# Will this change to a Trainium2 kernel pass its check?

The kernel runs 3 model parts in a row (switch, bloom560, glmedge) on the 8 cores of one Trainium2 chip. It is written with Tile and Bass and kept as a source tree under src/, which a build step joins into one file. The check builds it, runs it in the instruction-level simulator with the race detector on, and compares the outputs with a reference. The source before the change passes.

## The change

~~~diff
--- a/src/schedule.py
+++ b/src/schedule.py
@@ -37,21 +37,21 @@
     t, b, g = env.t, env.b, env.g
     env.enter("sw.norm")
     sw_inputs.load_tokens(env, t)
-    sw_inputs.load_attention(env, t)
     env.find_core()
     env.consts.first()
     sw_inputs.load_tables(env, t)
     sw_inputs.load_own(env, t)
     late = env.vec.load(LATE, "v_late_rows")
     env.w.open("start")
-    sw_qkv.norm(env, t)
     sw_qkv.gained_weights(env, t)
+    projection = sw_qkv.Projection(env, t)
+    sw_qkv.norm(env, t, projection.half)
     env.consts.rest()
     sw_attend.prepare(env, t)
     bl_inputs.clear_folded(env, b)
     bl_inputs.load_folded(env, b)
     env.enter("sw.qkv")
-    sw_qkv.project(env, t)
+    projection.queries()
     gl_inputs.load_small(env, g)
     bl_inputs.alibi(env, b)
     env.enter("sw.attn")
--- a/src/switch/inputs.py
+++ b/src/switch/inputs.py
@@ -9,18 +9,16 @@
     Load("sw_down", "experts", matrix("switch_w_down", 0), 3, (6, 12)),
 ]
 def load_tokens(env, t):
-    nc = env.nc
-    x = env.ins["switch_x"][:, :].rearrange("(n p) d -> p n d", p=P)
-    t["x"] = env.sb("sw_x")
-    for i in range(0, 8, 2):
-        nc.sync.dma_start(out=t["x"][:, i:i + 2, :], in_=x[:, i:i + 2, :])
-def load_attention(env, t):
-    t["g_a"] = env.sb("sw_ga")
-    with env.nc.allow_non_contiguous_dma("a gain, six numbers a partition"):
-        env.nc.scalar.dma_start(out=t["g_a"][:], in_=env.ins["switch_g_a"][:].rearrange("(p k) -> p k", p=P))
-    for name in "qkv":
-        raw = t["raw_" + name] = env.sb("sw_raw_w")
-        env.w.group([raw], [(raw[:], env.ins["switch_w_" + name][:, :].rearrange("(p k) c -> p k c", p=P))])
+    nc, x = env.nc, env.ins["switch_x"][:, :].rearrange("(n p) d -> p n d", p=P)
+    t["x"], t["g_a"] = env.sb("sw_x"), env.sb("sw_ga")
+    with nc.allow_non_contiguous_dma("a gain, six numbers a partition"):
+        nc.scalar.dma_start(out=t["g_a"][:], in_=env.ins["switch_g_a"][:].rearrange("(p k) -> p k", p=P))
+    for what in (0, 2, "q", "k", 4, 6, "v"):
+        if isinstance(what, int):
+            nc.sync.dma_start(out=t["x"][:, what:what + 2, :], in_=x[:, what:what + 2, :])
+        else:
+            raw = t["raw_" + what] = env.sb("sw_raw_w")
+            env.w.group([raw], [(raw[:], env.ins["switch_w_" + what][:, :].rearrange("(p k) c -> p k c", p=P))])
 def load_tables(env, t):
     nc, ins = env.nc, env.ins
     t["bias_a"], t["bias_b"] = env.sb("sw_bias_a"), env.sb("sw_bias_b")
--- a/src/switch/plan.py
+++ b/src/switch/plan.py
@@ -5,8 +5,8 @@
     Slot("sw_x", (8, D), "sw.norm", "sw.norm"),
     Slot("sw_sq", (D,), "sw.norm", "sw.norm", bufs=2),
     Slot("sw_ss", (2,), "sw.norm", "sw.norm", "f32", bufs=4),
-    Slot("sw_xs", (D,), "sw.norm", "sw.norm", bufs=3),
-    Slot("sw_ht", (KD, 1024), "sw.norm", "sw.attn"),
+    Slot("sw_xs", (D,), "sw.norm", "sw.norm", bufs=4),
+    *(Slot(f"sw_ht{n}", (KD, 512), "sw.norm", "sw.attn") for n in range(2)),
     Slot("sw_raw_w", (KD, 192), "sw.norm", "sw.qkv", bufs=3),
     Slot("sw_ga", (KD,), "sw.norm", "sw.norm"),
     Slot("sw_wq", (KD, 128), "sw.norm", "sw.qkv"),
@@ -14,9 +14,9 @@
     Slot("sw_wv", (KD, 128), "sw.norm", "sw.attn"),
     Slot("sw_bias_a", (BIAS_A,), "sw.norm", "sw.attn"),
     Slot("sw_bias_b", (BIAS_B,), "sw.norm", "sw.attn"),
-    Slot("sw_q", (1024,), "sw.qkv", "sw.attn"),
-    Slot("sw_qb", (512,), "sw.qkv", "sw.attn"),
-    *(Slot(f"sw_k{n}", (512,), "sw.qkv", "sw.attn") for n in range(2)),
+    Slot("sw_q", (1024,), "sw.norm", "sw.attn"),
+    Slot("sw_qb", (512,), "sw.norm", "sw.attn"),
+    *(Slot(f"sw_k{n}", (512,), "sw.norm", "sw.attn") for n in range(2)),
     Slot("sw_v", (8, 128), "sw.attn", "sw.attn"),
     Slot("sw_mix_t", (8, 128), "sw.norm", "sw.proj"),
     Slot("sw_mix_in", (8, 128), "sw.norm", "sw.proj"),
--- a/src/switch/qkv.py
+++ b/src/switch/qkv.py
@@ -4,9 +4,9 @@
 from src.common.norms import inverse_root, sum_squares
 from src.common.transpose import transpose_blocks
 from src.switch.config import D, EPS, KD
-def norm(env, t):
+def norm(env, t, project):
     nc = env.nc
-    t["ht"] = env.sb("sw_ht")
+    t["ht"] = [env.sb(f"sw_ht{n}") for n in range(2)]
     scales, scaled, flipped = {}, {}, {}
     def squares(g):
         ss = scales[g] = env.sb("sw_ss")
@@ -23,12 +23,12 @@
             flipped[g, i] = transpose_blocks(env, "low" if i else "mid", scaled.pop((g, i)), KD, step=KD)
     def copy(g):
         for i in (0, 1):
-            at = slice((2 * g + i) * P, (2 * g + i + 1) * P)
-            evacuate(env, t["ht"][:, :, at], flipped.pop((g, i))[:], "act" if i == 0 else "dve")
-    for g in range(6):
-        for back, stage in ((0, squares), (1, scale), (1, flip), (2, copy)):
-            if 0 <= g - back < 4:
-                stage(g - back)
+            at = slice((2 * (g % 2) + i) * P, (2 * (g % 2) + i + 1) * P)
+            evacuate(env, t["ht"][g // 2][:, :, at], flipped.pop((g, i))[:], "act" if i == 0 else "dve")
+    for stage, g in ((squares, 0), (squares, 1), (scale, 0), (flip, 0), (scale, 1), (flip, 1), (copy, 0), (copy, 1),
+                     (project, 0), (squares, 2), (squares, 3), (scale, 2), (flip, 2), (scale, 3), (flip, 3), (copy, 2),
+                     (copy, 3), (project, 1)):
+        stage(g)
 def gained_weights(env, t):
     nc = env.nc
     for name in "qkv":
@@ -39,25 +39,28 @@
         nc.gpsimd.tensor_tensor(out=w[:, :, 64:128], in0=raw[:, :, 128:192], in1=ga, op=ALU.mult)
 def backwards(ap):
     return ap.rearrange("p (n t) -> p n t", t=P)[:, :, ::-1]
-def project(env, t):
-    ht = t["ht"]
-    t["q"], t["qb"], t["k"] = env.sb("sw_q"), env.sb("sw_qb"), [env.sb(f"sw_k{n}") for n in range(2)]
-    ps = {name: env.ps("wide", [P, 1024], F32) for name in "qk"}
-    for n in range(2):
-        part = slice(n * 512, (n + 1) * 512)
+class Projection:
+    def __init__(self, env, t):
+        self.env, self.t = env, t
+        t["q"], t["qb"], t["k"] = env.sb("sw_q"), env.sb("sw_qb"), [env.sb(f"sw_k{n}") for n in range(2)]
+        self.ps = {name: env.ps("wide", [P, 1024], F32) for name in "qk"}
+    def half(self, n):
+        env, t, part = self.env, self.t, slice(n * 512, (n + 1) * 512)
         for name in "qk":
-            accumulate(env, ps[name][:, part], ((t["w" + name][:, k, :], ht[:, k, part]) for k in range(KD)))
-        evacuate(env, t["k"][n][:], ps["k"][:, part], "act")
-    tiles = ps["q"][:].rearrange("p (n t) -> p n t", t=P)
-    evacuate(env, backwards(t["q"][0:64, :]), tiles[0:64], "dve", scale=0.125)
-    evacuate(env, backwards(t["qb"][64:128, :]), tiles[64:128, bass.ds(env.half * 4, 4), :], "dve", scale=0.125)
+            accumulate(env, self.ps[name][:, part], ((t["w" + name][:, k, :], t["ht"][n][:, k, :]) for k in range(KD)))
+        evacuate(env, t["k"][n][:], self.ps["k"][:, part], "act")
+    def queries(self):
+        env, t = self.env, self.t
+        tiles = self.ps["q"][:].rearrange("p (n t) -> p n t", t=P)
+        evacuate(env, backwards(t["q"][0:64, :]), tiles[0:64], "dve", scale=0.125)
+        evacuate(env, backwards(t["qb"][64:128, :]), tiles[64:128, bass.ds(env.half * 4, 4), :], "dve", scale=0.125)
 def values(env, t):
     ht, banks = t["ht"], {}
     def product(n):
         banks[n] = env.ps("mid", [P, 4, P], F32)
         for j in range(4):
-            at = slice((4 * n + j) * P, (4 * n + j + 1) * P)
-            accumulate(env, banks[n][:, j, :], ((ht[:, k, at], t["wv"][:, k, :]) for k in range(KD)))
+            at = slice(j * P, (j + 1) * P)
+            accumulate(env, banks[n][:, j, :], ((ht[n][:, k, at], t["wv"][:, k, :]) for k in range(KD)))
     def copy(n):
         evacuate(env, t["v"][:, 4 * n:4 * n + 4, :], banks[n][:], "dve")
     return two_turns(product, copy)
~~~

## Review

The change splits sw_ht into two tiles, widens slots sw_q, sw_qb and sw_k back to sw.norm, and reorders loads. Which files does the source tree hold?

~~~text
$ wc -l src/*
    1 src/NAME
   32 src/bloom/attend.py
   11 src/bloom/config.py
   57 src/bloom/inputs.py
   73 src/bloom/mlp.py
   49 src/bloom/norm.py
   41 src/bloom/plan.py
   25 src/bloom/project.py
   51 src/bloom/qkv.py
  206 src/build.py
   64 src/common/arena.py
  108 src/common/attention.py
   40 src/common/consts.py
   36 src/common/env.py
   91 src/common/exchange.py
   15 src/common/kinds.py
   32 src/common/linear.py
   17 src/common/norms.py
    5 src/common/order.py
   68 src/common/pipe.py
   29 src/common/plan.py
   18 src/common/routes.py
   43 src/common/stream.py
    7 src/common/transpose.py
   29 src/common/vectors.py
    9 src/glm/config.py
   18 src/glm/down.py
   14 src/glm/fold.py
   35 src/glm/hidden.py
   10 src/glm/inputs.py
   16 src/glm/output.py
   21 src/glm/plan.py
   14 src/glm/prep.py
   15 src/main.py
  108 src/schedule.py
   33 src/switch/attend.py
   17 src/switch/combine.py
   14 src/switch/config.py
   73 src/switch/experts.py
   43 src/switch/inputs.py
   55 src/switch/plan.py
   21 src/switch/project.py
   63 src/switch/qkv.py
   53 src/switch/route.py
 1780 total
~~~

The tree lists 43 source files plus src/NAME, with src/schedule.py at 108 lines and src/common/arena.py at 64. How does src/schedule.py order the stages around env.enter and the projection?

~~~text
$ cat -n src/schedule.py | sed -n '1,80p'
1	from src.bloom import attend as bl_attend
2	from src.bloom import inputs as bl_inputs
3	from src.bloom import mlp as bl_mlp
4	from src.bloom import norm as bl_norm
5	from src.bloom import project as bl_project
6	from src.bloom import qkv as bl_qkv
7	from src.bloom.plan import BL_SLOTS
8	from src.common.env import Env
9	from src.common.linear import keep_warm
10	from src.common.plan import COMMON_SLOTS, attention_slots
11	from src.common.vectors import LATE
12	from src.glm import down as gl_down
13	from src.glm import hidden as gl_hidden
14	from src.glm import inputs as gl_inputs
15	from src.glm import output as gl_output
16	from src.glm import prep as gl_prep
17	from src.glm.plan import GL_SLOTS
18	from src.switch import attend as sw_attend
19	from src.switch import combine as sw_combine
20	from src.switch import experts as sw_experts
21	from src.switch import inputs as sw_inputs
22	from src.switch import project as sw_project
23	from src.switch import qkv as sw_qkv
24	from src.switch import route as sw_route
25	from src.switch.plan import SW_SLOTS
26	ORDER = ["sw.norm", "sw.qkv", "sw.attn", "sw.proj", "sw.combine", "bl.norm", "bl.qkv", "bl.attn", "bl.proj", "bl.up",
27	         "bl.down", "gl.prep", "gl.hidden", "gl.down", "gl.out"]
28	def run(tc, ins, outs):
29	    slots = COMMON_SLOTS + SW_SLOTS + BL_SLOTS + GL_SLOTS + attention_slots("sw") + attention_slots("bl")
30	    env = Env(tc, ins, outs, slots, ORDER, sw_inputs.SW_LOADS + bl_inputs.BL_LOADS + gl_inputs.GL_LOADS)
31	    with tc.manual_schedule():
32	        switch(env)
33	        bloom(env)
34	        glm(env)
35	    env.close()
36	def switch(env):
37	    t, b, g = env.t, env.b, env.g
38	    env.enter("sw.norm")
39	    sw_inputs.load_tokens(env, t)
40	    sw_inputs.load_attention(env, t)
41	    env.find_core()
42	    env.consts.first()
43	    sw_inputs.load_tables(env, t)
44	    sw_inputs.load_own(env, t)
45	    late = env.vec.load(LATE, "v_late_rows")
46	    env.w.open("start")
47	    sw_qkv.norm(env, t)
48	    sw_qkv.gained_weights(env, t)
49	    env.consts.rest()
50	    sw_attend.prepare(env, t)
51	    bl_inputs.clear_folded(env, b)
52	    bl_inputs.load_folded(env, b)
53	    env.enter("sw.qkv")
54	    sw_qkv.project(env, t)
55	    gl_inputs.load_small(env, g)
56	    bl_inputs.alibi(env, b)
57	    env.enter("sw.attn")
58	    t["v"] = env.sb("sw_v")
59	    sw_attend.attend(env, t, sw_qkv.values(env, t))
60	    sw_attend.swap(env, t)
61	    env.enter("sw.proj")
62	    env.vec.turn(LATE, late, "v_late")
63	    sw_route.busiest(env, t)
64	    sw_route.setup(env, t)
65	    keep_warm(env, 8)
66	    sw_project.project_out(env, t)
67	    first = sw_experts.one_round(env, t, meanwhile=lambda: while_tokens_travel(env))
68	    env.enter("sw.combine")
69	    sw_combine.more_rounds(env, t)
70	    bl_qkv.open_share(env, b)
71	    sw_combine.output(env, t, first, bl_norm.watch_first(env, t))
72	def while_tokens_travel(env):
73	    sw_route.turn_pickers(env, env.t)
74	    keep_warm(env, 10)
75	    bl_inputs.fold(env, env.b)
76	def bloom(env):
77	    t, b = env.t, env.b
78	    env.enter("bl.norm")
79	    bl_norm.first_norm(env, t, b)
80	    bl_qkv.share(env, b)
~~~

How does src/common/arena.py place slots?

~~~text
$ cat -n src/common/arena.py | sed -n '1,64p'
1	from dataclasses import dataclass
2	from math import prod
3	from concourse import mybir
4	from src.common.kinds import BF16, F32, P
5	SBUF_BYTES = 212_863 // 32 * 32
6	SIZE = {"bf16": 2, "f32": 4, "i32": 4}
7	BANKS = {"wide": (0, 2, 2), "mid": (4, 1, 2), "low": (6, 1, 2)}
8	BANK_BYTES = 2048
9	@dataclass
10	class Slot:
11	    name: str
12	    shape: tuple
13	    first: str
14	    last: str
15	    dtype: str = "bf16"
16	    bufs: int = 1
17	    parts: int = P
18	    @property
19	    def bytes(self):
20	        return -(-prod(self.shape) * SIZE[self.dtype] // 32) * 32
21	def place(slots, order):
22	    at = {stage: i for i, stage in enumerate(order)}
23	    spans = {s.name: (at[s.first], at[s.last]) for s in slots}
24	    assert len(spans) == len(slots), "two slots have one name"
25	    placed, offsets = [], {}
26	    for s in sorted(slots, key=lambda s: (spans[s.name][0] - spans[s.name][1], -s.bytes * s.bufs)):
27	        a, b = spans[s.name]
28	        taken = sorted((o, o + n) for o, n, c, d in placed if c <= b and a <= d)
29	        off = 0
30	        for lo, hi in taken:
31	            if off + s.bytes * s.bufs <= lo:
32	                break
33	            off = max(off, hi)
34	        assert off + s.bytes * s.bufs <= SBUF_BYTES, f"{s.name}: {off} + {s.bytes * s.bufs} bytes do not fit"
35	        placed.append((off, s.bytes * s.bufs, a, b))
36	        offsets[s.name] = off
37	    return offsets
38	class Arena:
39	    def __init__(self, env, slots, order):
40	        self.slots = {s.name: s for s in slots}
41	        self.offsets = place(slots, order)
42	        self.types = {"bf16": BF16, "f32": F32, "i32": mybir.dt.int32}
43	        self.pool = env.stack.enter_context(env.tc.tile_pool(name="arena", bufs=1))
44	        self.banks = env.stack.enter_context(env.tc.psum_pool(name="banks", bufs=1))
45	        self.order, self.now, self.count = list(order), 0, 0
46	    def enter(self, stage):
47	        self.now += 1
48	        assert self.order[self.now - 1] == stage, f"stage {stage} is out of order"
49	    def sbuf(self, name):
50	        s = self.slots[name]
51	        now = self.order[self.now - 1]
52	        live = self.order[self.order.index(s.first):self.order.index(s.last) + 1]
53	        assert now in live, f"{name} lives in {live}, not in {now}"
54	        self.count += 1
55	        return self.pool.tile(
56	            [s.parts, *s.shape], self.types[s.dtype], name=f"{name}_{self.count}", tag=name, bufs=s.bufs,
57	            offset=self.offsets[name])
58	    def psum(self, name, shape, dtype):
59	        first, banks, bufs = BANKS[name]
60	        self.count += 1
61	        assert prod(shape[1:]) * (4 if dtype == F32 else 2) <= banks * BANK_BYTES
62	        return self.banks.tile(
63	            shape, dtype, name=f"{name}_{self.count}", tag=name, bufs=bufs, offset=first * BANK_BYTES,
64	            padded_shape=[P, banks * BANK_BYTES // (4 if dtype == F32 else 2)] if len(shape) == 2 else None)
~~~

The arena places slots by stage interval, so neighbours may share bytes, and the wide PSUM tag has two buffers of two banks. Hazards so far: wide buffers held longer, and bytes of widened slots. How do norm and project use them in src/switch/qkv.py?

~~~text
$ cat -n src/switch/qkv.py | sed -n '1,63p'
1	import concourse.bass as bass
2	from src.common.kinds import ALU, F32, P, bcast
3	from src.common.linear import accumulate, evacuate, two_turns
4	from src.common.norms import inverse_root, sum_squares
5	from src.common.transpose import transpose_blocks
6	from src.switch.config import D, EPS, KD
7	def norm(env, t):
8	    nc = env.nc
9	    t["ht"] = env.sb("sw_ht")
10	    scales, scaled, flipped = {}, {}, {}
11	    def squares(g):
12	        ss = scales[g] = env.sb("sw_ss")
13	        for i in (0, 1):
14	            sum_squares(env, ss[:, i:i + 1], t["x"][:, 2 * g + i, :], env.sb("sw_sq")[:], on="act" if i else "dve")
15	        inverse_root(env, ss[:], ss[:], 1.0 / D, EPS)
16	    def scale(g):
17	        for i in (0, 1):
18	            xs = scaled[g, i] = env.sb("sw_xs")
19	            nc.vector.tensor_scalar(out=xs[:], in0=t["x"][:, 2 * g + i, :], scalar1=scales[g][:, i:i + 1],
20	                                    scalar2=None, op0=ALU.mult)
21	    def flip(g):
22	        for i in (0, 1):
23	            flipped[g, i] = transpose_blocks(env, "low" if i else "mid", scaled.pop((g, i)), KD, step=KD)
24	    def copy(g):
25	        for i in (0, 1):
26	            at = slice((2 * g + i) * P, (2 * g + i + 1) * P)
27	            evacuate(env, t["ht"][:, :, at], flipped.pop((g, i))[:], "act" if i == 0 else "dve")
28	    for g in range(6):
29	        for back, stage in ((0, squares), (1, scale), (1, flip), (2, copy)):
30	            if 0 <= g - back < 4:
31	                stage(g - back)
32	def gained_weights(env, t):
33	    nc = env.nc
34	    for name in "qkv":
35	        raw = t["raw_" + name]
36	        w = t["w" + name] = env.sb("sw_w" + name)
37	        ga = bcast(t["g_a"][:], 64)
38	        nc.gpsimd.tensor_tensor(out=w[:, :, 0:64], in0=raw[:, :, bass.ds(env.half * 64, 64)], in1=ga, op=ALU.mult)
39	        nc.gpsimd.tensor_tensor(out=w[:, :, 64:128], in0=raw[:, :, 128:192], in1=ga, op=ALU.mult)
40	def backwards(ap):
41	    return ap.rearrange("p (n t) -> p n t", t=P)[:, :, ::-1]
42	def project(env, t):
43	    ht = t["ht"]
44	    t["q"], t["qb"], t["k"] = env.sb("sw_q"), env.sb("sw_qb"), [env.sb(f"sw_k{n}") for n in range(2)]
45	    ps = {name: env.ps("wide", [P, 1024], F32) for name in "qk"}
46	    for n in range(2):
47	        part = slice(n * 512, (n + 1) * 512)
48	        for name in "qk":
49	            accumulate(env, ps[name][:, part], ((t["w" + name][:, k, :], ht[:, k, part]) for k in range(KD)))
50	        evacuate(env, t["k"][n][:], ps["k"][:, part], "act")
51	    tiles = ps["q"][:].rearrange("p (n t) -> p n t", t=P)
52	    evacuate(env, backwards(t["q"][0:64, :]), tiles[0:64], "dve", scale=0.125)
53	    evacuate(env, backwards(t["qb"][64:128, :]), tiles[64:128, bass.ds(env.half * 4, 4), :], "dve", scale=0.125)
54	def values(env, t):
55	    ht, banks = t["ht"], {}
56	    def product(n):
57	        banks[n] = env.ps("mid", [P, 4, P], F32)
58	        for j in range(4):
59	            at = slice((4 * n + j) * P, (4 * n + j + 1) * P)
60	            accumulate(env, banks[n][:, j, :], ((ht[:, k, at], t["wv"][:, k, :]) for k in range(KD)))
61	    def copy(n):
62	        evacuate(env, t["v"][:, 4 * n:4 * n + 4, :], banks[n][:], "dve")
63	    return two_turns(product, copy)
~~~

The arena gives each tag its own buffer count and offset, and asserts that every stage interval fits in SBUF. Which intervals do the other slots of src/switch/plan.py have?

~~~text
$ cat -n src/switch/plan.py | sed -n '1,55p'
1	from src.common.arena import Slot
2	from src.switch.config import BIAS_A, BIAS_B, D, EXPERTS, F, KD, KF, SLOTS, STACK
3	SLOT_COLS = EXPERTS * SLOTS
4	SW_SLOTS = [
5	    Slot("sw_x", (8, D), "sw.norm", "sw.norm"),
6	    Slot("sw_sq", (D,), "sw.norm", "sw.norm", bufs=2),
7	    Slot("sw_ss", (2,), "sw.norm", "sw.norm", "f32", bufs=4),
8	    Slot("sw_xs", (D,), "sw.norm", "sw.norm", bufs=3),
9	    Slot("sw_ht", (KD, 1024), "sw.norm", "sw.attn"),
10	    Slot("sw_raw_w", (KD, 192), "sw.norm", "sw.qkv", bufs=3),
11	    Slot("sw_ga", (KD,), "sw.norm", "sw.norm"),
12	    Slot("sw_wq", (KD, 128), "sw.norm", "sw.qkv"),
13	    Slot("sw_wk", (KD, 128), "sw.norm", "sw.qkv"),
14	    Slot("sw_wv", (KD, 128), "sw.norm", "sw.attn"),
15	    Slot("sw_bias_a", (BIAS_A,), "sw.norm", "sw.attn"),
16	    Slot("sw_bias_b", (BIAS_B,), "sw.norm", "sw.attn"),
17	    Slot("sw_q", (1024,), "sw.qkv", "sw.attn"),
18	    Slot("sw_qb", (512,), "sw.qkv", "sw.attn"),
19	    *(Slot(f"sw_k{n}", (512,), "sw.qkv", "sw.attn") for n in range(2)),
20	    Slot("sw_v", (8, 128), "sw.attn", "sw.attn"),
21	    Slot("sw_mix_t", (8, 128), "sw.norm", "sw.proj"),
22	    Slot("sw_mix_in", (8, 128), "sw.norm", "sw.proj"),
23	    Slot("sw_wo", (8, D), "sw.norm", "sw.proj"),
24	    Slot("sw_own", (D,), "sw.norm", "sw.proj"),
25	    Slot("sw_gm", (D,), "sw.norm", "sw.proj"),
26	    Slot("sw_x2", (D,), "sw.proj", "sw.combine", "f32"),
27	    Slot("sw_sq2", (D // 2,), "sw.proj", "sw.proj", bufs=2),
28	    Slot("sw_sums", (2,), "sw.proj", "sw.proj", "f32"),
29	    Slot("sw_ss2", (1,), "sw.proj", "sw.proj", "f32"),
30	    Slot("sw_h2", (D,), "sw.proj", "sw.combine"),
31	    Slot("sw_gates", (8, EXPERTS), "sw.norm", "sw.combine"),
32	    Slot("sw_gown", (EXPERTS,), "sw.norm", "sw.combine"),
33	    Slot("sw_each", (EXPERTS,), "sw.proj", "sw.combine"),
34	    Slot("sw_by_core", (16,), "sw.proj", "sw.combine"),
35	    Slot("sw_mask", (8, EXPERTS), "sw.proj", "sw.combine"),
36	    Slot("sw_mown", (EXPERTS,), "sw.proj", "sw.combine"),
37	    Slot("sw_most", (2,), "sw.proj", "sw.combine", "f32"),
38	    Slot("sw_rounds", (1,), "sw.proj", "sw.combine", "i32"),
39	    Slot("sw_pos", (EXPERTS,), "sw.proj", "sw.combine", "f32"),
40	    Slot("sw_pick", (SLOT_COLS,), "sw.proj", "sw.combine"),
41	    Slot("sw_gpick", (STACK, 128), "sw.proj", "sw.combine"),
42	    Slot("sw_gpick_t", (STACK, 128), "sw.proj", "sw.combine"),
43	    Slot("sw_gpick_t_more", (STACK, 128), "sw.combine", "sw.combine"),
44	    Slot("sw_out", (8, KD * SLOTS), "sw.proj", "sw.combine"),
45	    Slot("sw_in", (8, KD * SLOTS), "sw.proj", "sw.combine"),
46	    Slot("sw_gate", (KD, F), "sw.norm", "sw.combine"),
47	    Slot("sw_up", (KD, F), "sw.norm", "sw.combine"),
48	    Slot("sw_down", (KF, D), "sw.norm", "sw.combine"),
49	    Slot("sw_hid", (KF, SLOT_COLS), "sw.proj", "sw.combine"),
50	    Slot("sw_act", (SLOT_COLS,), "sw.proj", "sw.combine", "f32", bufs=4),
51	    *(Slot(f"sw_back{j}", (D,), "sw.proj", "sw.combine") for j in range(STACK)),
52	    *(Slot(f"sw_home{j}", (D,), "sw.proj", "sw.combine") for j in range(STACK)),
53	    *(Slot(f"sw_home_more{j}", (D,), "sw.combine", "sw.combine") for j in range(STACK)),
54	    Slot("sw_y0", (D,), "sw.combine", "gl.prep"),
55	]
~~~

The change moves the q and k weight loads between token loads in src/switch/inputs.py, while the v load still follows them all. They go through env.w.group, which is likely the stream of src/common/stream.py. Which queue does a group take?

~~~text
$ cat -n src/common/stream.py | sed -n '1,43p'
1	from dataclasses import dataclass
2	from typing import Callable
3	from src.common.kinds import P, rows
4	from src.common.order import after
5	RING = 6
6	@dataclass
7	class Load:
8	    slot: str
9	    window: str
10	    source: Callable
11	    step: int
12	    part: tuple = (0, None)
13	def matrix(name, tile=None):
14	    def source(env):
15	        w = env.ins[name]
16	        w = w[:, :] if tile is None else w[tile, :, :]
17	        return w.rearrange("(k p) c -> p k c", p=P)
18	    return source
19	def on_all_partitions(name, width):
20	    return lambda env: rows(env.ins[name], 0, [[0, P], [width, 1], [1, width]])
21	class Stream:
22	    def __init__(self, env, loads):
23	        self.env, self.loads, self.tiles, self.turn = env, loads, {}, 0
24	        self.sems = [env.tc.alloc_semaphore(f"stream{i}") for i in range(RING)]
25	    def group(self, tiles, dmas, behind=None):
26	        sem = self.sems[self.turn % RING]
27	        self.turn += 1
28	        with self.env.tc.tile_critical(name="loads", done={(sem, 16 * len(dmas)): tiles}) as section:
29	            for dst, src in dmas:
30	                self.env.nc.sync.dma_start(out=dst, in_=src).then_inc(sem, 16)
31	        if behind is not None:
32	            after(self.env, section, behind)
33	    def open(self, window, behind=None):
34	        for load in self.loads:
35	            if load.window == window:
36	                src = load.source(self.env)
37	                if load.slot not in self.tiles:
38	                    self.tiles[load.slot] = self.env.sb(load.slot)
39	                dst, (first, last) = self.tiles[load.slot], load.part
40	                steps = [slice(k, k + load.step) for k in range(first, last or src.shape[1], load.step)]
41	                self.group([dst], [(dst[:, k, :], src[:, k, :]) for k in steps], behind)
42	    def __getitem__(self, slot):
43	        return self.tiles[slot]
~~~

Open hazards: bytes after slots move, and the third wide tile before the q and k banks are read. Which lines of src/bloom hold Slot intervals, or sizes?

~~~text
$ grep -rnE 'Slot\(|attention_slots|^[A-Z_, ]+ = ' src/bloom
src/bloom/config.py:1:D = 1024
src/bloom/config.py:2:KD = D // 128
src/bloom/config.py:3:NEW = 768
src/bloom/config.py:4:KQ = NEW // 128
src/bloom/config.py:5:TAIL = (D - NEW) // KQ
src/bloom/config.py:6:F = 4096
src/bloom/config.py:7:FH = F // 2
src/bloom/config.py:8:KF = FH // 128
src/bloom/config.py:9:EPS = 1e-5
src/bloom/config.py:10:SPAN = 1024
src/bloom/config.py:11:MASKED = -1.0e30
src/bloom/inputs.py:5:BL_LOADS = [
src/bloom/mlp.py:8:RING = ["mid", "low", "mid", "low"]
src/bloom/plan.py:3:BL_SLOTS = [
src/bloom/plan.py:4:    Slot("bl_wq", (KQ, 128), "sw.norm", "bl.qkv"),
src/bloom/plan.py:5:    Slot("bl_wk", (KQ, 128), "sw.norm", "bl.qkv"),
src/bloom/plan.py:6:    Slot("bl_wv", (KQ, 128), "sw.norm", "bl.attn"),
src/bloom/plan.py:7:    Slot("bl_tail", (3, KQ, 128), "sw.norm", "sw.proj"),
src/bloom/plan.py:8:    Slot("bl_ga", (2, KQ), "sw.norm", "sw.proj"),
src/bloom/plan.py:9:    Slot("bl_ba", (2, KQ), "sw.norm", "sw.proj"),
src/bloom/plan.py:10:    Slot("bl_wo", (8, D), "sw.proj", "bl.proj"),
src/bloom/plan.py:11:    Slot("bl_up", (KD, FH), "sw.proj", "bl.up"),
src/bloom/plan.py:12:    Slot("bl_down", (KF, D), "bl.qkv", "bl.down"),
src/bloom/plan.py:13:    Slot("bl_fold", (2, KQ, 128), "sw.proj", "sw.proj", "f32"),
src/bloom/plan.py:14:    Slot("bl_bq", (1,), "sw.proj", "bl.attn", "f32"),
src/bloom/plan.py:15:    Slot("bl_bk", (1,), "sw.proj", "bl.attn", "f32"),
src/bloom/plan.py:16:    Slot("bl_bv", (1,), "sw.proj", "bl.attn", "f32"),
src/bloom/plan.py:17:    Slot("bl_slope_raw", (2,), "sw.qkv", "bl.attn"),
src/bloom/plan.py:18:    Slot("bl_slope", (2,), "sw.qkv", "bl.attn", "f32"),
src/bloom/plan.py:19:    Slot("bl_gap_raw", (SPAN,), "sw.qkv", "sw.attn", "i32"),
src/bloom/plan.py:20:    Slot("bl_bias", (2, SPAN), "sw.qkv", "bl.attn", "f32"),
src/bloom/plan.py:21:    Slot("bl_bo", (1, D), "bl.qkv", "bl.proj"),
src/bloom/plan.py:22:    Slot("bl_bdown", (1, D), "bl.qkv", "bl.down"),
src/bloom/plan.py:23:    Slot("bl_x", (D,), "bl.qkv", "bl.proj", "f32"),
src/bloom/plan.py:24:    Slot("bl_stats", (4, 6), "sw.combine", "bl.proj", "f32"),
src/bloom/plan.py:25:    Slot("bl_agg", (2,), "sw.combine", "bl.proj", "f32"),
src/bloom/plan.py:26:    Slot("bl_rstd", (1,), "sw.combine", "bl.proj", "f32"),
src/bloom/plan.py:27:    Slot("bl_xh", (D,), "bl.norm", "bl.proj"),
src/bloom/plan.py:28:    Slot("bl_ht", (KQ, 128), "bl.norm", "bl.qkv"),
src/bloom/plan.py:29:    *(Slot(f"bl_hall{part}", (8, k, 128), "sw.proj", "bl.attn") for part, k in enumerate((1, 2, 3))),
(53 lines in all)
~~~

The arena lines gave wide two buffers, and mid and low two each, so any wide allocation between the first and last use of the q and k banks counts. Which lines of src/ take a PSUM tile?

~~~text
$ grep -rnE '\.ps\(|transpose_blocks\(|\.psum\(|keep_warm\(|halves\(' src
src/bloom/norm.py:31:    flipped = [transpose_blocks(env, bank, xh[:, k:NEW], KQ // 2, step=KQ) for bank, k in (("mid", 0), ("low", KQ // 2))]
src/bloom/norm.py:45:        flipped = transpose_blocks(env, bank, xh[:, part], KD // 2)
src/bloom/inputs.py:33:    ps = env.ps("low", [P, 4], F32)
src/bloom/project.py:19:    halves(env, D, product, residual)
src/bloom/qkv.py:15:        self.ps = {name: env.ps("wide", [P, 1024], F32) for name in "qk"}
src/bloom/qkv.py:16:        self.vs = [env.ps("mid", [P, 4, P], F32) for _ in range(2)]
src/switch/experts.py:11:        ps = env.ps("low" if k == 2 else "mid", [P, 2, COLS], F32)
src/switch/experts.py:61:    halves(env, D, product, add)
src/switch/route.py:10:    ps = env.ps("low", [P, EXPERTS], F32)
src/switch/route.py:15:    row = env.ps("low", [P, P], F32)
src/switch/route.py:25:    ps = env.ps("low", [P, EXPERTS], F32)
src/switch/route.py:41:    flipped = env.ps("low", [P, STACK, P], BF16)
src/switch/project.py:15:    halves(env, D, product, residual)
src/switch/qkv.py:23:            flipped[g, i] = transpose_blocks(env, "low" if i else "mid", scaled.pop((g, i)), KD, step=KD)
src/switch/qkv.py:45:    ps = {name: env.ps("wide", [P, 1024], F32) for name in "qk"}
src/switch/qkv.py:57:        banks[n] = env.ps("mid", [P, 4, P], F32)
src/schedule.py:65:    keep_warm(env, 8)
src/schedule.py:74:    keep_warm(env, 10)
src/schedule.py:81:    keep_warm(env, 22)
src/schedule.py:89:    keep_warm(env, 12)
src/schedule.py:102:    keep_warm(env, 20)
src/common/transpose.py:2:def transpose_blocks(env, bank, x, n, step=1):
src/common/transpose.py:3:    out = env.ps(bank, [P, n, P], BF16)
src/common/pipe.py:15:        self.banks = [env.ps(slot, [P, 512], F32) for slot in slots]
src/common/vectors.py:20:        ps = env.ps("low", [P, P], BF16)
src/common/env.py:34:        return self.arena.psum(name, shape, dtype)
src/common/linear.py:7:def keep_warm(env, turns, bank="mid"):
src/common/linear.py:8:    ps = env.ps(bank, [P, 512], F32)
src/common/linear.py:11:def halves(env, width, product, each):
src/common/linear.py:13:        ps = env.ps("low" if n else "mid", [P, width // 2], F32)
src/common/attention.py:26:        ps = self.s_ps[i] = self.env.ps("wide", [P, 1024], F32)
src/common/attention.py:46:        ps = self.t_ps[i] = self.env.ps("mid", [P, 8, P], BF16)
src/common/attention.py:63:            step.out = self.env.ps("low", [P, len(step.units), HEAD], F32)
src/common/attention.py:80:            self.bank = self.env.ps("low", [P, 4, P], F32)
src/glm/down.py:11:        ps = env.ps("low" if n % 2 else "mid", [P, 512], F32)
src/glm/output.py:12:    keep_warm(env, 12, "wide")
src/glm/output.py:13:    ps = env.ps("low", [P, OUT], F32)
src/glm/hidden.py:8:    scale, ps = env.sb("gl_scale"), env.ps("wide", [P, 1], F32)
src/glm/hidden.py:15:    ps = {(name, n): env.ps("low" if n else "mid", [P, HALF], F32) for n in range(2) for name in ("gate", "up")}
src/glm/hidden.py:34:    flipped = transpose_blocks(env, "wide", g["hid"][:, n * HALF:(n + 1) * HALF], KF // 2)
~~~

The arena asserts that slots of one stage fit, and common slots share that space. Which slots and intervals does src/common/plan.py add?

~~~text
$ cat -n src/common/plan.py | sed -n '1,29p'
1	from src.common.arena import Slot
2	from src.common.vectors import LATE, count
3	COMMON_SLOTS = [
4	    Slot("c_ident", (128,), "sw.norm", "gl.out"),
5	    Slot("c_mirror", (128,), "sw.norm", "sw.attn"),
6	    Slot("c_one", (1,), "sw.norm", "gl.out"),
7	    Slot("c_note", (1,), "sw.norm", "gl.out", bufs=2),
8	    Slot("c_warm", (512,), "sw.norm", "gl.out"),
9	    Slot("c_before", (128,), "sw.norm", "sw.combine"),
10	    Slot("c_block", (128,), "sw.norm", "sw.combine"),
11	    Slot("c_raw", (128,), "sw.norm", "sw.attn", "i32"),
12	    Slot("c_count", (128,), "sw.norm", "sw.combine", "f32"),
13	    Slot("c_eps0", (1,), "sw.norm", "gl.hidden", "f32"),
14	    Slot("c_eps1", (1,), "sw.norm", "gl.prep", "f32"),
15	    Slot("v_late_rows", (128,), "sw.norm", "sw.proj"),
16	    Slot("v_late", (count(LATE),), "sw.proj", "gl.prep", "f32"),
17	    Slot("c_odd", (576,), "sw.norm", "gl.down"),
18	]
19	def attention_slots(layer):
20	    stage = f"{layer}.attn"
21	    return [
22	        Slot(f"{layer}_at_s", (1024,), stage, stage, "f32", bufs=3),
23	        Slot(f"{layer}_at_p", (1024,), stage, stage, bufs=3),
24	        Slot(f"{layer}_at_pt", (8, 128), stage, stage, bufs=3),
25	        Slot(f"{layer}_at_top", (1,), stage, stage, "f32", bufs=4),
26	        Slot(f"{layer}_at_sum", (2,), stage, stage, "f32", bufs=4),
27	        Slot(f"{layer}_at_inv", (2,), stage, stage, "f32", bufs=4),
28	        Slot(f"{layer}_at_mix", (128,), stage, stage, bufs=2),
29	    ]
~~~

The list of bloom slots ended at line 29 of src/bloom/plan.py, and several begin at sw.norm or sw.qkv. Which slots remain in that file?

~~~text
$ cat -n src/bloom/plan.py | sed -n '28,41p'
28	    Slot("bl_ht", (KQ, 128), "bl.norm", "bl.qkv"),
29	    *(Slot(f"bl_hall{part}", (8, k, 128), "sw.proj", "bl.attn") for part, k in enumerate((1, 2, 3))),
30	    *(Slot(f"bl_{name}{n}", (512,), "bl.qkv", "bl.attn") for name in "qk" for n in range(2)),
31	    *(Slot(f"bl_v{n}", (4, 128), "bl.qkv", "bl.attn") for n in range(2)),
32	    Slot("bl_mix_t", (8, 128), "bl.attn", "bl.proj"),
33	    Slot("bl_mix_in", (8, 128), "bl.attn", "bl.proj"),
34	    Slot("bl_x2", (D,), "bl.proj", "bl.down", "f32"),
35	    *(Slot(f"bl_pair{who}", (KD, 128), "bl.proj", "bl.up") for who in range(2)),
36	    *(Slot(f"bl_hid{who}", (KF, 128), "bl.up", "bl.down") for who in range(2)),
37	    Slot("bl_theirs", (D,), "bl.up", "bl.down"),
38	    Slot("bl_from", (D,), "bl.up", "bl.down"),
39	    Slot("bl_y1", (D,), "bl.down", "gl.down"),
40	    Slot("bl_y1_every", (8, D), "bl.up", "gl.out"),
41	]
~~~

The SBUF sum of stage sw.norm needs the glm slots, which no line has shown yet. Which lines of src/glm set them?

~~~text
$ grep -rnE '^[A-Z_, ]+ = |Slot\("gl_[a-z_0-9]*"|Slot\(f|sw_x\b|"x"\]|\["ht"\]|raw_' src/glm
src/glm/config.py:1:D = 2048
src/glm/config.py:2:HALF_D = 1024
src/glm/config.py:3:KD = D // 128
src/glm/config.py:4:KH = KD // 2
src/glm/config.py:5:F = 6144
src/glm/config.py:6:FC = F // 8
src/glm/config.py:7:KF = FC // 128
src/glm/config.py:8:OUT = D // 8
src/glm/config.py:9:EPS = 1e-6
src/glm/inputs.py:3:GL_LOADS = [
src/glm/plan.py:3:GL_SLOTS = [
src/glm/plan.py:4:    Slot("gl_gate", (KD, FC), "bl.qkv", "gl.hidden"),
src/glm/plan.py:5:    Slot("gl_up", (KD, FC), "bl.up", "gl.hidden"),
src/glm/plan.py:6:    Slot("gl_down", (KF, D), "bl.up", "gl.down"),
src/glm/plan.py:7:    Slot("gl_fold", (FC,), "bl.up", "bl.up", bufs=6),
src/glm/plan.py:8:    Slot("gl_pick", (128,), "sw.norm", "gl.down"),
src/glm/plan.py:9:    Slot("gl_scale", (1,), "gl.hidden", "gl.hidden", "f32"),
src/glm/plan.py:10:    *(Slot(f"gl_sq{half}", (4, 128), "gl.prep", "gl.hidden") for half in range(2)),
src/glm/plan.py:11:    *(Slot(f"gl_at{half}", (4, 64), "bl.down", "gl.prep") for half in range(2)),
src/glm/plan.py:12:    *(Slot(f"gl_all{half}", (2, 4 * 64), "bl.up", "gl.prep") for half in range(2)),
src/glm/plan.py:13:    *(Slot(f"gl_ht{half}", (4, 128), "gl.prep", "gl.hidden") for half in range(2)),
src/glm/plan.py:14:    Slot("gl_act", (FC // 2,), "gl.hidden", "gl.hidden", "f32", bufs=2),
src/glm/plan.py:15:    Slot("gl_hid", (FC,), "gl.hidden", "gl.down"),
src/glm/plan.py:16:    *(Slot(f"gl_hid_t{n}", (KF // 2, 128), "gl.down", "gl.down") for n in range(2)),
src/glm/plan.py:17:    Slot("gl_part", (D,), "gl.down", "gl.out"),
src/glm/plan.py:18:    Slot("gl_parts", (8, OUT), "bl.down", "gl.out"),
src/glm/plan.py:19:    Slot("gl_sum", (OUT,), "gl.out", "gl.out"),
src/glm/plan.py:20:    Slot("gl_y", (8, OUT), "bl.up", "gl.out"),
src/glm/hidden.py:6:HALF = FC // 2
src/glm/hidden.py:18:            nc.tensor.matmul(ps[name, n][:], lhsT=g["ht"][k // 4][:, k % 4, :],
src/glm/prep.py:9:    g["ht"], g["sq"] = ([env.sb(f"gl_{name}{half}") for half in range(2)] for name in ("ht", "sq"))
src/glm/prep.py:11:        ht = g["ht"][half]
~~~

The sizes of the switch slots depend on D, KD, KF, F, EXPERTS, SLOTS, BIAS_A, BIAS_B and STACK of src/switch/config.py. Which values do these constants have?

~~~text
$ cat -n src/switch/config.py | sed -n '1,14p'
1	TOKENS = 1024
2	D = 768
3	KD = D // 128
4	HEADS = 12
5	F = 1536
6	KF = F // 128
7	EXPERTS = 8
8	EPS = 1e-6
9	SLOTS = 32
10	ROUNDS = 4
11	STACK = 2
12	BIAS_A = 1920
13	BIAS_B = 1408
14	ROW = 2047
~~~

With D 768 the sw.norm sum 146336 stays under 212832. The exact byte offsets were not worked out. Does the check on the changed kernel agree with a pass?

## Verdict

1. The change mixes weight groups with token loads, calls gained_weights before norm, has norm run both halves of the projection, splits sw_ht and starts q and k slots in sw.norm.
2. Memory: arena.py lines 28-36 separate slots live in one stage. Slots live in sw.norm sum to 146336 bytes (132160 switch, 9280 bloom, 256 glm, 4640 common), below 212832. Exact offsets were not worked out, so fragmentation stays open, unlikely to fail.
3. PSUM: q and k hold both wide buffers. The grep shows wide taken next at attention.py line 26, after queries; each half fills one 2048-byte bank. mid and low have two buffers, and copy(0), copy(1) precede flip(2).
4. Engine order: project(0) on PE waits for Pool's weights (qkv.py lines 38-39). These need raw tiles and the gain, loaded by sync and scalar DMAs, none needing norm. DVE and Act copies of g 0 and 1 need only the flips ahead of project(0). No cycle.
5. Semaphores: the q, k and v groups keep their order, ahead of those of start.
6. Values: both sw_ht tiles receive their four blocks; halves and values index the same columns.
7. The heaviest risk, a blocked queue in norm, does not fire.

Forecast: passes.

## The check

~~~text
tile_stack_switch_bloom560_glmedge.py: 42 modules, 1618 lines
Relative error of output 0 in the simulator: 3.939e-03
Relative error of output 1 in the simulator: 6.661e-03
Relative error of output 2 in the simulator: 7.801e-03
1 passed
~~~

## What the pass rests on

The check printed one pass, so the forecast held. The safety of the split norm likely rests most on the traced order of copy(1) before project(0), since project(0) reads all 512 columns of sw_ht0. How does the kernel fail when these two stages change places?

In norm of src/switch/qkv.py, copy(0) and copy(1) each write two of the four 128-column blocks of sw_ht0, and project(0) multiplies all 512 columns. With project(0) traced before copy(1), PE should wait for copy(0) alone of the two, and copy(1) should become a later write that waits for PE. PE should then read columns 256 to 511 of sw_ht0 while they are unwritten, a bad read rather than a race or a deadlock.

~~~diff
--- a/src/switch/qkv.py
+++ b/src/switch/qkv.py
@@ -25,8 +25,8 @@
         for i in (0, 1):
             at = slice((2 * (g % 2) + i) * P, (2 * (g % 2) + i + 1) * P)
             evacuate(env, t["ht"][g // 2][:, :, at], flipped.pop((g, i))[:], "act" if i == 0 else "dve")
-    for stage, g in ((squares, 0), (squares, 1), (scale, 0), (flip, 0), (scale, 1), (flip, 1), (copy, 0), (copy, 1),
-                     (project, 0), (squares, 2), (squares, 3), (scale, 2), (flip, 2), (scale, 3), (flip, 3), (copy, 2),
+    for stage, g in ((squares, 0), (squares, 1), (scale, 0), (flip, 0), (scale, 1), (flip, 1), (copy, 0), (project, 0),
+                     (copy, 1), (squares, 2), (squares, 3), (scale, 2), (flip, 2), (scale, 3), (flip, 3), (copy, 2),
                      (copy, 3), (project, 1)):
         stage(g)
 def gained_weights(env, t):
~~~

Bad read: the kernel should build, and the simulator should stop in accumulate, reporting partially uninitialized SBUF bytes in the sw_ht0 tile.

~~~text
tile_stack_switch_bloom560_glmedge.py: 42 modules, 1618 lines
E   concourse.bass_interp.WorkerFailure: Worker process crashed during simulation: 1 (exit code 1), 2 (exit code 1), 3 (exit code 1), 4 (exit code 1), 5 (exit code 1), 6 (exit code 1), 7 (exit code 1), 8 (exit code 1)
E   Worker 1 raised RuntimeError: Attempt to read data for sbuf tensor sw_ht0_31_212 (id: 34) accessed memory that's partially uninitialized [len(self.mem_ids) = 370]
E   caused by RuntimeError: in instruction I-266: OpDebugInfo(OpDebugInfoData { op_name: None, tensorizer_id: None, filename: Some("tile_stack_switch_bloom560_glmedge.py"), lineno: Some(300), bass_funcname: Some("common_linear__accumulate"), kernel_name: Some("test_tile_stack_switch_bloom560_glmedge:timed_kernel"), 
E   (The other workers' errors are in this exception's `raised`, and on stderr.)
1 failed
~~~

## Why

In src/switch/qkv.py the changed norm traces copy(0) and copy(1) before project(0). These copies write the four 128-column blocks of sw_ht0, and project(0) multiplies all 512 columns; copy(2), copy(3) and project(1) stand likewise for sw_ht1. The changed kernel passed. With project(0) placed before copy(1), which writes two of the four blocks, worker 1 stopped in common_linear__accumulate at a read of partially uninitialized memory in sw_ht0_31_212; the message prints no columns. That run bears out the order for sw_ht0; no run isolates the order for sw_ht1, the SBUF placement, the two wide PSUM buffers or the stream semaphores. In these runs, the kernel failed when a projection was traced before one of the copy stages that fill its input tile, and it held when all of them came first.

Read before the verdict: src/schedule.py:1-80, src/common/arena.py:1-64, src/switch/qkv.py:1-63, src/switch/plan.py:1-55, src/common/stream.py:1-43, src/common/plan.py:1-29, src/bloom/plan.py:28-41, src/switch/config.py:1-14.
